# Will this change to a Trainium2 kernel pass its check?

The kernel runs 3 model parts in a row (internvit, dcn, santa) on the 8 cores of one Trainium2 chip. It is written with Tile and Bass and kept as a source tree under src/, which a build step joins into one file. The check builds it, runs it in the instruction-level simulator with the race detector on, and compares the outputs with a reference. The source before the change passes.

## The change

~~~diff
--- a/src/common/norms.py
+++ b/src/common/norms.py
@@ -1,4 +1,4 @@
-from src.common.kinds import ACT, ALU, repeat
+from src.common.kinds import ACT, ALU
 from src.common.tables import LN_EXP
 def row_stats(nc, stats, x, parts, mv=None, width=512):
     for j in parts:
@@ -12,35 +12,4 @@
     nc.scalar.activation(out, scratch, ACT.Exp, scale=-0.5)
 def center_scale(nc, out, x, mean, inv):
     nc.vector.tensor_scalar(out, x, mean, inv, ALU.subtract, ALU.mult)
-class ColumnNorm:
-    def __init__(self, env, x, ps, inv, center, square, eps, group=8):
-        self.env, self.nc, self.x, self.ps, self.inv, self.eps = env, env.nc, x, ps, inv, eps
-        self.center, self.square = center, square
-        self.chunks = x.shape[1]
-        self.groups = [slice(g, g + group) for g in range(0, self.chunks, group)]
-        self.weights = env.consts.mean[self.chunks * 128][:]
-    def _mean(self, i, x, chunks):
-        for c in range(chunks.start, chunks.stop):
-            last = self.nc.tensor.matmul(self.ps[:, i, :], self.weights, x[:, c, :], start=c == 0, stop=c == self.chunks - 1)
-        return last
-    def mean(self):
-        return [self._mean(0, self.x, g) for g in self.groups][-1]
-    def squares(self, engine="act"):
-        for g in self.groups:
-            mean, c, sq = repeat(self.ps[:, 0, :], 1, g.stop - g.start), self.center[:, g, :], self.square[:, g, :]
-            self.nc.vector.tensor_sub(c, self.x[:, g, :], mean)
-            if engine == "act":
-                self.nc.scalar.activation(sq, c, ACT.Square)
-            else:
-                self.nc.vector.tensor_mul(sq, c, c)
-    def variance(self):
-        for g in self.groups:
-            self._mean(1, self.square, g)
-        rstd(self.env, self.inv[:, 0, :], self.ps[:, 1, :], self.eps, self.inv[:, 1, :])
-    def gain(self, gain):
-        for g in self.groups:
-            self.nc.vector.tensor_mul(self.center[:, g, :], self.center[:, g, :], gain[:, g, :])
-    def scale(self, out, tokens=slice(None)):
-        inv = repeat(self.inv[:, 0, tokens], 1, self.chunks)
-        self.nc.vector.tensor_mul(out, self.center[:, :, tokens], inv)
 
--- a/src/common/rows.py
+++ b/src/common/rows.py
@@ -5,12 +5,12 @@
 def blocks(n):
     return [slice(i, min(i + 32, n)) for i in range(0, n, 32)]
 class Far:
-    def __init__(self, name, rows, width, start=0):
-        self.name, self.rows, self.width, self.start, self.tensor = name, rows, width, start, None
+    def __init__(self, name, rows, width, start=0, gap=0):
+        self.name, self.rows, self.width, self.start, self.gap, self.tensor = name, rows, width, start, gap, None
     def __call__(self, env):
         if self.tensor is None:
-            self.tensor = env.nc.dram_tensor(f"{self.name}_far", [self.rows, self.width], BF16)
-        return self.tensor[:, :]
+            self.tensor = env.nc.dram_tensor(f"{self.name}_far", [self.rows, self.width + self.gap], BF16)
+        return self.tensor[:, : self.width]
     def store(self, env, out):
         env.nc.sync.dma_start(out=out[self.start : self.start + self.rows, :], in_=self(env))
 class FarRows:
--- /dev/null
+++ b/src/common/spread.py
@@ -0,0 +1,7 @@
+def split(env, parts, rows):
+    env.nc.vector.tensor_copy(parts[:, 0], rows)
+    env.nc.vector.tensor_sub(parts[:, 1], rows, parts[:, 0])
+def spread(env, out, parts):
+    for i, part in enumerate(parts):
+        env.nc.tensor.matmul(out, env.consts.ones[:], part, start=i == 0, stop=i == 1)
+
--- a/src/internvit/back.py
+++ b/src/internvit/back.py
@@ -1,5 +1,4 @@
 from src.common import warm
-from src.common.tables import LN_EXP
 from src.internvit import finish, mlp
 from src.internvit.front import Project
 def send_part(env, half):
@@ -7,24 +6,35 @@
 def first_half(env):
     banks = env.banks.ids("iv_mlp")
     second, up = Project(env, 1, env.banks.ring("iv_second")), mlp.Up(env, 0, banks)
-    up.multiply(0, range(0, 4))
+    up.multiply(0)
+    up.multiply(1)
+    up.spread(banks[4:6])
+    for m in (0, 1):
+        up.norm(m)
+    up.multiply(2)
+    up.multiply(3)
     second.project(0)
     second.project(1)
-    up.multiply(0, range(4, 8))
-    second.center()
-    up.multiply(1, range(0, 5))
+    for m in (2, 3):
+        up.norm(m)
     second.send()
-    up.multiply(1, range(5, 8))
-    for m in range(4):
-        if m > 1:
-            up.multiply(m)
-        up.gelu(m)
-    mlp.down(env, 0, banks[5:] + banks[:5])
+    env.stream.enter("iv_down0", depth=8, after=["iv_xgall1"], upto="sa_wup_7")
+    mlp.down(env, 0, banks[5:] + banks[:5], range(0, 4))
+    second.mean()
+    mlp.down(env, 0, banks[:4], range(4, 8))
     send_part(env, 0)
+    second.variance()
+    second.keep()
 def second_half(env):
     banks = env.banks.ids("iv_mlp")
-    mlp.up(env, 1, banks[1:])
-    env.tables.use(LN_EXP)
+    up = mlp.Up(env, 1, banks[1:])
+    up.multiply(0)
+    up.multiply(1)
+    up.spread((banks[5], banks[0]))
+    up.multiply(2)
+    up.multiply(3)
+    for m in range(4):
+        up.norm(m)
     finish.scale(env, 0, finish.total(env, 0, env.banks.ring("iv_small")))
     env.exchange.gather(env.sb["dcn_xT"][:], env.sb["iv_yT0"][:], "R p c t -> S p R c t")
     mlp.down(env, 1, banks)
--- a/src/internvit/finish.py
+++ b/src/internvit/finish.py
@@ -8,5 +8,5 @@
     accumulate(env.nc, ps[:].rearrange("p c t -> p (c t)"), pairs)
     return ps
 def scale(env, half, ps):
-    add_scaled(env, "internvit_ls_m", ps, env.sb[f"iv_xbb{half}"], env.sb[f"iv_yT{half}"], range(CHUNKS))
+    add_scaled(env, env.vectors.cols("internvit_ls_m"), ps, env.sb[f"iv_xbb{half}"], env.sb[f"iv_yT{half}"], range(CHUNKS))
 
--- a/src/internvit/fold.py
+++ b/src/internvit/fold.py
@@ -1,11 +1,15 @@
+from src.common.kinds import ALU
 from src.common.matmul import accumulate
 from src.internvit.config import CHUNKS
-def bias_column(env):
-    env.nc.vector.tensor_copy(env.sb["iv_bm"][:], env.vectors.cols("internvit_b_m"))
-def bias(env, ring):
-    nc, sb, vec = env.nc, env.sb, env.vectors
-    ps = ring.next([128, 4])
+def columns(env):
+    for i, name in enumerate(("g_m", "b_m")):
+        env.nc.vector.tensor_copy(env.sb["iv_gb"][:, :, i], env.vectors.cols(f"internvit_{name}"))
+def coefficients(env, ring):
+    nc, coef = env.nc, env.sb["iv_coef"]
+    ps = ring.next([128, 4, 2])
     for m in range(4):
-        accumulate(nc, ps[:, m : m + 1], [(env.stream.chunk("iv_wup", c)[:, m * 128 : (m + 1) * 128], sb["iv_bm"][:, c : c + 1]) for c in range(CHUNKS)])
-    nc.vector.tensor_add(sb["iv_bup"][:], ps[:], vec.cols("internvit_b_up"))
+        cols = slice(m * 128, (m + 1) * 128)
+        accumulate(nc, ps[:, m, :], [(env.stream.chunk("iv_wup", c)[:, cols], env.sb["iv_gb"][:, c, :]) for c in range(CHUNKS)])
+    nc.vector.tensor_scalar(coef[:, :, 0], ps[:, :, 0], -1.0, None, ALU.mult)
+    nc.vector.tensor_add(coef[:, :, 1], ps[:, :, 1], env.vectors.cols("internvit_b_up"))
 
--- a/src/internvit/front.py
+++ b/src/internvit/front.py
@@ -7,14 +7,17 @@
     def project(self, part):
         self.ps.append(self.ring.next([128, 4, 64]))
         proj.project(self.env, self.half, self.ps[part], part)
-    def center(self):
-        self.norm = proj.Norm(self.env, self.half, self.ring)
-        self.norm.center()
     def send(self):
-        self.norm.scale()
         sb, half = self.env.sb, self.half
-        self.env.exchange.gather(sb[f"iv_h2all{half}"][:], sb[f"iv_h2{half}"][:], "R p c t -> S p R c t")
-        proj.keep(self.env, half, self.ps)
+        self.env.exchange.gather(sb[f"iv_xgall{half}"][:], sb[f"iv_xg{half}"][:], "R p c t -> S p R c t")
+        proj.keep(self.env, half, self.ps, "xb", "x1")
+    def mean(self):
+        self.statistics = proj.Statistics(self.env, self.half, self.ring)
+        self.statistics.mean()
+    def variance(self):
+        self.statistics.variance()
+    def keep(self):
+        proj.keep(self.env, self.half, self.ps, "xbb", "xbb")
 def vectors(env, ring):
     for page in (0, 1):
         env.vectors.turn(page, ring)
@@ -64,21 +67,24 @@
     sb = env.sb
     env.exchange.scatter(sb[f"iv_mixr{half}"][:], sb["iv_mixT"][:, half])
     if half == 0:
-        env.stream.enter("iv_attend0", depth=8, after=["iv_mixr0"], upto="dcn_wd3_7")
+        env.stream.enter("iv_attend0", depth=8, after=["iv_mixr0"], upto="dcn_wd3_2")
     else:
-        env.stream.enter("iv_up0", depth=8, after=["iv_h2all0", "iv_mixr1"], upto="sa_wup_7")
+        env.stream.enter("iv_up0", depth=8, after=["iv_mixr1"], upto="sa_wup_4")
+def send_first(env, first):
+    first.send()
+    env.stream.enter("iv_attend0", depth=8, after=["iv_xgall0"], upto="dcn_wd3_5")
 def attention(env, units, steps, folds):
     first = Project(env, 0, units)
     steps |= {
         6: [lambda: vectors(env, units)],
-        7: [lambda: proj.scaled_biases(env), lambda: fold.bias_column(env)],
+        7: [lambda: proj.scaled_biases(env), lambda: fold.columns(env)],
         17: [lambda: send_mix(env, 0)],
         20: [lambda: proj.residual(env, 0, units)],
         22: [lambda: first.project(0)],
-        23: [lambda: first.project(1)],
-        25: [first.center],
-        27: [first.send],
-        28: [lambda: proj.residual(env, 1, units)],
+        23: [lambda: first.project(1), lambda: send_first(env, first)],
+        25: [first.mean],
+        27: [first.variance],
+        28: [first.keep, lambda: proj.residual(env, 1, units)],
     }
     for k in range(TICKS):
         units.tick(k)
@@ -86,9 +92,7 @@
             step()
     units.finish()
     send_mix(env, 1)
-    warm.keep(env, env.banks.ids("iv_warm")[0], 6, env.sb["iv_mixT"][:, 0])
-    fold.bias(env, units)
-    warm.keep(env, env.banks.ids("iv_warm")[0], 13, env.sb["iv_mixT"][:, 0])
+    fold.coefficients(env, units)
     for step in folds:
         step()
 
--- a/src/internvit/mlp.py
+++ b/src/internvit/mlp.py
@@ -1,5 +1,8 @@
 from src.common import evac
+from src.common.kinds import ALU
+from src.common.matmul import accumulate
 from src.common.pipeline import Group
+from src.common.spread import spread
 from src.internvit.config import CHUNKS
 ALL = slice(None)
 def weights(env, name):
@@ -8,30 +11,30 @@
     def __init__(self, env, half, banks):
         self.env, self.half = env, half
         self.ps = [env.banks.take(b, [128, 512]) for b in banks[:4]]
-    def multiply(self, m, chunks=range(CHUNKS)):
-        h2 = self.env.sb[f"iv_h2all{self.half}"]
-        for c in chunks:
-            lhsT = self.env.stream.chunk("iv_wup", c)[:, m * 128 : (m + 1) * 128]
-            self.env.nc.tensor.matmul(self.ps[m][:], lhsT, h2[:, :, c, :], start=c == 0, stop=c == CHUNKS - 1)
-    def gelu(self, m):
-        evac.gelu(self.env, self.env.sb[f"iv_hid{self.half}_{m}"][:], self.ps[m][:], self.env.sb["iv_bup"][:, m : m + 1])
-def up(env, half, banks):
-    sb = env.sb
-    h2, groups = sb[f"iv_h2all{half}"], []
-    for m in range(4):
-        pairs = [(env.stream.chunk("iv_wup", c)[:, m * 128 : (m + 1) * 128], h2[:, :, c, :]) for c in range(CHUNKS)]
-        out, bias = sb[f"iv_hid{half}_{m}"][:], sb["iv_bup"][:, m : m + 1]
-        groups.append(Group([128, 512], [(ALL, pairs)], "act", lambda ps, out=out, bias=bias: evac.gelu(env, out, ps, bias), out))
-    env.pipeline.run(f"iv_up{half}", groups, banks, weights(env, "iv_wup") + [h2[:]], [sb["iv_bup"][:]])
-def down(env, half, banks):
+    def multiply(self, m):
+        xg = self.env.sb[f"iv_xgall{self.half}"]
+        cols = slice(m * 128, (m + 1) * 128)
+        accumulate(self.env.nc, self.ps[m][:], [(self.env.stream.chunk("iv_wup", c)[:, cols], xg[:, :, c, :]) for c in range(CHUNKS)])
+    def spread(self, banks):
+        env = self.env
+        for k, (name, bank) in enumerate(zip(("iv_mean", "iv_inv_m"), banks)):
+            ps = env.banks.take(bank, [128, 8, 64])
+            spread(env, ps[:], [env.sb[f"iv_stats{self.half}"][:, :, i, k, :] for i in (0, 1)])
+            env.nc.scalar.copy(env.sb[name][:], ps[:].rearrange("p r t -> p (r t)"))
+    def norm(self, m):
+        sb, pre = self.env.sb, self.env.sb[f"iv_pre{m % 2}"][:]
+        self.env.nc.vector.scalar_tensor_tensor(pre, sb["iv_mean"][:], sb["iv_coef"][:, m, 0:1], self.ps[m][:], ALU.mult, ALU.add)
+        self.env.nc.vector.tensor_mul(pre, pre, sb["iv_inv_m"][:])
+        evac.gelu(self.env, sb[f"iv_hid{self.half}_{m}"][:], pre, sb["iv_coef"][:, m, 1:2])
+def down(env, half, banks, chunks=range(CHUNKS)):
     nc, sb = env.nc, env.sb
     part, groups = sb[f"iv_part{half}"], []
     hid = [sb[f"iv_hid{half}_{k}"][:] for k in range(4)]
-    for n in range(CHUNKS):
+    for n in chunks:
         pairs = [(env.stream.chunk("iv_wdown", k)[:, n * 128 : (n + 1) * 128], hid[k]) for k in range(4)]
         engine, out = "act" if n % 2 else "dve", part[:, :, n, :]
         def empty(ps, engine=engine, out=out):
             return evac.copy(nc, engine, out, ps.rearrange("p (s t) -> p s t", t=64))
         groups.append(Group([128, 512], [(ALL, pairs)], engine, empty, part[:]))
-    env.pipeline.run(f"iv_down{half}", groups, banks, weights(env, "iv_wdown") + hid)
+    env.pipeline.run(f"iv_down{half}_{chunks.start}", groups, banks, weights(env, "iv_wdown") + hid)
 
--- a/src/internvit/plan.py
+++ b/src/internvit/plan.py
@@ -34,8 +34,13 @@
         Buf("iv_own", [64, 2, 1024], BF16, "load", "iv_proj0"),
         Buf("iv_lsb_a", [128, 8], F32, "load", "iv_proj1"),
         Buf("iv_lsb_m", [128, 8], F32, "load", "iv_proj1"),
-        Buf("iv_bm", [128, 8], BF16, "iv_attend0", "iv_proj1"),
-        Buf("iv_bup", [128, 4], F32, "iv_norm", "iv_up1"),
+        Buf("iv_lsg", [128, 8], F32, "load", "iv_proj1"),
+        Buf("iv_gb", [128, 8, 2], BF16, "iv_attend0", "iv_proj1"),
+        Buf("iv_coef", [128, 4, 2], F32, "iv_proj0", "iv_up1"),
+        Buf("iv_mean", [128, 512], F32, "iv_up0", "iv_up1"),
+        Buf("iv_inv_m", [128, 512], F32, "iv_up0", "iv_up1"),
+        Buf("iv_pre0", [128, 512], F32, "iv_up0", "iv_up1"),
+        Buf("iv_pre1", [128, 512], F32, "iv_up0", "iv_up1"),
     ]
     out += [Buf("iv_inv", [128, 2, 512], F32, "iv_attend0", "iv_proj0")]
     out += [Buf(f"iv_pt{i}", [128, 512], BF16, "iv_values", "iv_proj0") for i in range(4)]
@@ -52,12 +57,15 @@
     out += halves("iv_mixr", [128, 8, 64], BF16, ("iv_values", "iv_values"), ("iv_proj0", "iv_up0"))
     out += halves("iv_xb", [128, 8, 64], F32, ("iv_attend0", "iv_attend0"), normed)
     out += halves("iv_xbb", [128, 8, 64], F32, ("iv_attend0", "iv_attend0"), ("iv_finish0", "dcn_first"))
+    out += halves("iv_xbg", [128, 8, 64], F32, ("iv_attend0", "iv_attend0"), ("iv_proj0", "iv_up0"))
     out += halves("iv_x1", [128, 8, 64], BF16, proj, normed)
     out += halves("iv_c", [128, 8, 64], BF16, proj, normed)
     out += halves("iv_sq", [128, 8, 64], BF16, proj, normed)
-    out += halves("iv_inv_m", [128, 2, 64], F32, proj, normed)
-    out += halves("iv_h2", [128, 8, 64], BF16, proj, down)
-    out += halves("iv_h2all", [128, 8, 8, 64], BF16, ("iv_values", "iv_proj1"), up)
+    out += halves("iv_row", [1, 3, 64], F32, proj, normed)
+    out += halves("iv_parts", [1, 2, 2, 64], BF16, proj, down)
+    out += halves("iv_stats", [1, 8, 2, 2, 64], BF16, ("iv_values", "iv_proj1"), up)
+    out += halves("iv_xg", [128, 8, 64], BF16, proj, down)
+    out += halves("iv_xgall", [128, 8, 8, 64], BF16, ("iv_values", "iv_proj1"), up)
     for m in range(4):
         out += [Buf(f"iv_hid{b}_{m}", [128, 512], BF16, up[b], down[b]) for b in (0, 1)]
     out += halves("iv_part", [128, 8, 8, 64], BF16, down, ("iv_up1", "dcn_deep2"))
--- a/src/internvit/proj.py
+++ b/src/internvit/proj.py
@@ -1,6 +1,7 @@
 from src.common.kinds import ALU, BF16, repeat
 from src.common.matmul import accumulate
-from src.common.norms import ColumnNorm
+from src.common.norms import rstd
+from src.common.spread import split
 from src.common.tokens import OWN
 from src.common.transpose import turn
 from src.internvit.config import CHUNKS, EPS
@@ -8,36 +9,46 @@
     nc, sb, vec = env.nc, env.sb, env.vectors
     nc.vector.tensor_mul(sb["iv_lsb_a"][:], vec.cols("internvit_ls_a"), vec.cols("internvit_b_o"))
     nc.vector.tensor_mul(sb["iv_lsb_m"][:], vec.cols("internvit_ls_m"), vec.cols("internvit_b_down"))
+    nc.vector.tensor_mul(sb["iv_lsg"][:], vec.cols("internvit_ls_a"), vec.cols("internvit_g_m"))
 def residual(env, half, ring):
     nc, sb = env.nc, env.sb
     ps = ring.next([128, CHUNKS, OWN], BF16)
     for c in range(CHUNKS):
         turn(env, ps[:, c, :], sb["iv_own"][:, half, c * 128 : (c + 1) * 128])
-    nc.vector.tensor_add(sb[f"iv_xb{half}"][:], ps[:], repeat(sb["iv_lsb_a"][:], 2, OWN))
-    nc.vector.tensor_add(sb[f"iv_xbb{half}"][:], sb[f"iv_xb{half}"][:], repeat(sb["iv_lsb_m"][:], 2, OWN))
+    xb = sb[f"iv_xb{half}"][:]
+    nc.vector.tensor_add(xb, ps[:], repeat(sb["iv_lsb_a"][:], 2, OWN))
+    nc.vector.tensor_mul(sb[f"iv_xbg{half}"][:], xb, env.vectors.spread("internvit_g_m", OWN))
+    nc.vector.tensor_add(sb[f"iv_xbb{half}"][:], xb, repeat(sb["iv_lsb_m"][:], 2, OWN))
 def project(env, half, ps, part):
     chunks = range(part * CHUNKS // 2, (part + 1) * CHUNKS // 2)
     for m in chunks:
         pairs = [(env.stream.chunk("iv_wo", r)[:, m * 128 : (m + 1) * 128], env.sb[f"iv_mixr{half}"][:, r, :]) for r in range(8)]
         accumulate(env.nc, ps[:, m - chunks.start, :], pairs)
-    add_scaled(env, "internvit_ls_a", ps, env.sb[f"iv_xb{half}"], env.sb[f"iv_x1{half}"], chunks)
-def keep(env, half, parts):
-    xbb, n = env.sb[f"iv_xbb{half}"], CHUNKS // 2
+    add_scaled(env, env.sb["iv_lsg"][:], ps, env.sb[f"iv_xbg{half}"], env.sb[f"iv_xg{half}"], chunks)
+def keep(env, half, parts, x, out):
+    n = CHUNKS // 2
     for i, ps in enumerate(parts):
-        add_scaled(env, "internvit_ls_a", ps, xbb, xbb, range(i * n, (i + 1) * n))
+        add_scaled(env, env.vectors.cols("internvit_ls_a"), ps, env.sb[f"iv_{x}{half}"], env.sb[f"iv_{out}{half}"], range(i * n, (i + 1) * n))
 def add_scaled(env, gain, ps, x, out, chunks):
     for i, m in enumerate(chunks):
-        env.nc.vector.scalar_tensor_tensor(out[:, m, :], ps[:, i, :], env.vectors.col(gain, m), x[:, m, :], ALU.mult, ALU.add)
-class Norm:
+        env.nc.vector.scalar_tensor_tensor(out[:, m, :], ps[:, i, :], gain[:, m : m + 1], x[:, m, :], ALU.mult, ALU.add)
+class Statistics:
     def __init__(self, env, half, ring):
-        x1, c, sq, inv, self.h2 = (env.sb[f"iv_{n}{half}"][:] for n in ("x1", "c", "sq", "inv_m", "h2"))
-        self.columns = ColumnNorm(env, x1, ring.next([128, 2, OWN]), inv, c, sq, EPS)
-        self.gain = env.vectors.spread("internvit_g_m", OWN)
-    def center(self):
-        self.columns.mean()
-        self.columns.squares("dve")
-    def scale(self):
-        self.columns.variance()
-        self.columns.gain(self.gain)
-        self.columns.scale(self.h2)
+        self.env, self.half, self.ps = env, half, ring.next([128, 2, OWN])
+        self.x1, self.c, self.sq, self.row, self.parts = (env.sb[f"iv_{n}{half}"][:] for n in ("x1", "c", "sq", "row", "parts"))
+        self.weights = env.consts.mean[CHUNKS * 128][:]
+    def _mean(self, i, x):
+        for c in range(CHUNKS):
+            self.env.nc.tensor.matmul(self.ps[:, i, :], self.weights, x[:, c, :], start=c == 0, stop=c == CHUNKS - 1)
+    def mean(self):
+        self._mean(0, self.x1)
+        self.env.nc.vector.tensor_sub(self.c, self.x1, repeat(self.ps[:, 0, :], 1, CHUNKS))
+        self.env.nc.vector.tensor_mul(self.sq, self.c, self.c)
+    def variance(self):
+        env, sb, half = self.env, self.env.sb, self.half
+        self._mean(1, self.sq)
+        env.nc.scalar.copy(self.row[:, 0], self.ps[0:1, 0, :])
+        rstd(env, self.row[:, 1], self.ps[0:1, 1, :], EPS, self.row[:, 2])
+        split(env, self.parts, self.row[:, 0:2])
+        env.exchange.gather(sb[f"iv_stats{half}"][:], self.parts, "R p i k t -> S p R i k t")
 
--- a/src/results.py
+++ b/src/results.py
@@ -3,7 +3,7 @@
 from src.common.rows import Far, FarRows, PairedRows
 from src.common.tokens import CUTS
 from src.santa.config import PAIR
-FAR = {"y0_1": Far("y0_1", 512, 1024, 512), "y1": Far("y1", 512, 2048), "y2": Far("y2", 192, 2048)}
+FAR = {"y0_1": Far("y0_1", 512, 1024, 512), "y1": Far("y1", 512, 2048, gap=32), "y2": Far("y2", 192, 2048)}
 Y0 = (PairedRows("y0_0", 1024), FarRows(FAR["y0_1"], 1024, CUTS[1]))
 Y1 = FarRows(FAR["y1"], 1024, CUTS[0], rows=128, split=True)
 Y2 = [FarRows(FAR["y2"], 512, [(0, PAIR, 0)], rows=PAIR, split=True, part=i, parts=2, at=64 * i) for i in (0, 1)]
--- a/src/santa/norm.py
+++ b/src/santa/norm.py
@@ -1,5 +1,6 @@
 from src.common import halves
 from src.common.kinds import repeat
+from src.common.spread import split, spread
 from src.dcn.norm import sides
 from src.santa.config import EPS, HALF, MINE, OWN, PAIR
 def tokens(env, chunks=slice(None)):
@@ -38,14 +39,10 @@
     def combine(self):
         mine, other = (self.sb["sa_statsr"][:, h::2].rearrange("p q k t -> p k q t") for h in (0, 1))
         halves.combine(self.env, self.rows[:, 0], self.rows[:, 1], self.sb["sa_scratch"][:], mine, other, EPS)
-        high, low = self.parts[:, 0], self.parts[:, 1]
-        self.nc.vector.tensor_copy(high, self.rows[:])
-        self.nc.vector.tensor_sub(low, self.rows[:], high)
+        split(self.env, self.parts[:], self.rows[:])
     def spread(self, ring):
         ps = ring.next([128, 2, 4, PAIR])
-        for i in (0, 1):
-            rhs = self.parts[:, i].rearrange("p k q t -> p (k q t)")
-            self.nc.tensor.matmul(ps[:].rearrange("p k q t -> p (k q t)"), self.env.consts.ones[:], rhs, start=i == 0, stop=i == 1)
+        spread(self.env, ps[:].rearrange("p k q t -> p (k q t)"), [self.parts[:, i].rearrange("p k q t -> p (k q t)") for i in (0, 1)])
         self.nc.vector.tensor_copy(self.sb["sa_inv"][:], ps[:, 0])
         self.nc.vector.tensor_copy(self.sb["sa_total"][:], ps[:, 1])
 
--- a/src/schedule.py
+++ b/src/schedule.py
@@ -52,10 +52,10 @@
 def layers(env):
     sb, meet = env.sb, env.exchange.open
     units, steps = front.keys_and_values(env)
-    with meet([sb[n][:] for n in ("iv_mixr0", "iv_mixr1", "iv_h2all0")], 3, "first"):
+    with meet([sb[n][:] for n in ("iv_mixr0", "iv_xgall0", "iv_stats0", "iv_mixr1")], 4, "first"):
         folds = [lambda: dcn_first.fold(env, "dcn_wd1"), lambda: dcn_first.fold(env, "dcn_wc0"), lambda: dcn_first.bias_plus_one(env)]
         front.attention(env, units, steps, folds)
-    with meet([sb[n][:] for n in ("iv_h2all1", "iv_recv0")], 2, "second"):
+    with meet([sb[n][:] for n in ("iv_xgall1", "iv_stats1", "iv_recv0")], 3, "second"):
         back.first_half(env)
     with meet([sb[n][:] for n in ("dcn_xT", "iv_recv1", "dcn_hid1r", "dcn_x1r")], 4, "third"):
         back.second_half(env)
~~~

## Review

The diff adds buffers with string lifetimes to src/internvit/plan.py and replaces iv_h2all, iv_h2 and iv_bup. Where is Buf defined, and where are phases such as iv_up0 entered?

~~~text
$ grep -rnE 'class Buf|Buf\b.*import|def enter|\.enter\(|phase|PHASES|arena' src
src/internvit/front.py:67:        env.stream.enter("iv_attend0", depth=8, after=["iv_mixr0"], upto="dcn_wd3_7")
src/internvit/front.py:69:        env.stream.enter("iv_up0", depth=8, after=["iv_h2all0", "iv_mixr1"], upto="sa_wup_7")
src/internvit/plan.py:1:from src.common.arena import Buf
src/schedule.py:4:from src.common.arena import Arena
src/schedule.py:27:        pool = stack.enter_context(tc.tile_pool(name="arena", bufs=1))
src/schedule.py:41:    env.stream.enter("load", depth=8, upto="dcn_wc1_15")
src/dcn/flow.py:22:    env.stream.enter("dcn_deep2", depth=8, behind="third left", upto="sa_wdown_3")
src/dcn/plan.py:1:from src.common.arena import Buf
src/common/arena.py:7:class Buf:
src/common/arena.py:50:    assert plan.lateness < float("inf"), "arena: no plan fits"
src/common/stream.py:2:from src.common.arena import Buf
src/common/stream.py:30:    def enter(self, stage, depth=1, behind=None, after=(), upto=None):
src/common/rows.py:1:from src.common.arena import Buf
src/common/consts.py:1:from src.common.arena import Buf
src/common/vectors.py:1:from src.common.arena import Buf
src/common/env.py:10:    def __init__(self, tc, ins, outs, arena, banks):
src/common/env.py:12:        self.sb, self.banks = arena, banks
src/common/env.py:19:        self.consts = Consts(tc.nc, arena)
src/santa/flow.py:13:    env.stream.enter("sa_norm", depth=8, after=["sa_hall"])
src/santa/plan.py:1:from src.common.arena import Buf
src/build.py:3:The modules import each other as usual, by full path: "from src.common.arena import place", "from src.common import arena".
~~~

The result places class Buf at line 7 of src/common/arena.py and an assertion on a plan at line 50 of it; the phase names come from files such as src/schedule.py. How does src/common/arena.py choose the address of each buffer?

~~~text
$ cat -n src/common/arena.py | sed -n '1,80p'
1	import random
2	from src.common.kinds import size_of
3	ALIGN = 64
4	SMALL = 2048
5	PROLOGUE = 3
6	LIMIT = 207 * 1024
7	class Buf:
8	    def __init__(self, name, shape, dtype, first, last, need=None, early=None):
9	        self.name, self.shape, self.dtype, self.first, self.last = name, list(shape), dtype, first, last
10	        self.need, self.early = need, early
11	    def bytes(self):
12	        n = size_of(self.dtype)
13	        for d in self.shape[1:]:
14	            n *= d
15	        return -(-n // ALIGN) * ALIGN
16	class Plan:
17	    def __init__(self, bufs, stages, seed):
18	        self.at = {s: i for i, s in enumerate(stages)}
19	        self.stages = stages
20	        self.placed, self.offset, self.born = [], {}, {}
21	        fixed, rng = [b for b in bufs if b.first is not None], random.Random(seed)
22	        rng.shuffle(fixed)
23	        weight = {b.name: b.bytes() * rng.uniform(1, 8) for b in fixed}
24	        fixed.sort(key=lambda b: (self.at[b.last] < PROLOGUE, -weight[b.name]))
25	        fits = all(self.put(b, self.at[b.first]) for b in fixed)
26	        born, self.lateness = 0, 0 if fits else float("inf")
27	        for b in bufs if fits else ():
28	            if b.first is None:
29	                tries = range(max(born, self.at[b.early]), self.at[b.need] + 1)
30	                born = next((s for s in tries if self.put(b, s)), len(stages))
31	                self.lateness += born * b.bytes() if born < len(stages) else float("inf")
32	    def put(self, b, born):
33	        last, n = self.at[b.last], b.bytes()
34	        assert born <= last, b.name
35	        busy = sorted((o, o + m) for o, m, lo, hi in self.placed if lo <= last and born <= hi)
36	        gaps, end = [], 0
37	        for o, e in busy + [(LIMIT, LIMIT)]:
38	            if o - end >= n:
39	                gaps.append((end, o))
40	            end = max(end, e)
41	        if not gaps:
42	            return False
43	        small = n < SMALL and b.first is not None
44	        spot = gaps[-1][1] - n if small else gaps[0][0] if b.first is None else min(gaps, key=lambda g: g[1] - g[0])[0]
45	        self.placed.append((spot, n, born, last))
46	        self.offset[b.name], self.born[b.name] = spot, self.stages[born]
47	        return True
48	def best_plan(bufs, stages, tries=200):
49	    plan = min((Plan(bufs, stages, seed) for seed in range(tries)), key=lambda p: p.lateness)
50	    assert plan.lateness < float("inf"), "arena: no plan fits"
51	    return plan
52	class Arena:
53	    def __init__(self, pool, stages, bufs):
54	        self.pool = pool
55	        self.bufs = {b.name: b for b in bufs}
56	        assert len(self.bufs) == len(bufs), "two buffers of one name"
57	        self.plan = best_plan(bufs, stages)
58	        self.tiles = {}
59	    def __getitem__(self, name):
60	        if name not in self.tiles:
61	            b = self.bufs[name]
62	            self.tiles[name] = self.pool.tile(b.shape, b.dtype, name=name, tag=name, offset=self.plan.offset[name])
63	        return self.tiles[name]
~~~

Buffers can share bytes when their stage ranges do not meet (lines 32 to 47), and line 62 asks the pool for a tile at that fixed offset; the ordering behind a former owner was not shown. What stage order, pools and exchanges does src/schedule.py set, a file that the diff itself changes?

~~~text
$ cat -n src/schedule.py | sed -n '1,80p'
1	from contextlib import ExitStack
2	from src import results
3	from src.common import consts, vectors
4	from src.common.arena import Arena
5	from src.common.banks import Banks
6	from src.common.env import Env
7	from src.common.kinds import ENG, PSUM
8	from src.common.tables import LN_EXP
9	from src.dcn import config as dcn_config
10	from src.dcn import first as dcn_first
11	from src.dcn import flow as dcn_flow
12	from src.dcn import plan as dcn_plan
13	from src.dcn import weights as dcn_weights
14	from src.internvit import back, front, qkv
15	from src.internvit import config as iv_config
16	from src.internvit import plan as iv_plan
17	from src.internvit import weights as iv_weights
18	from src.santa import config as sa_config
19	from src.santa import flow as sa_flow
20	from src.santa import plan as sa_plan
21	from src.santa import weights as sa_weights
22	STAGES = ["load", "iv_norm", "iv_values", "iv_attend0", "iv_proj0", "iv_proj1", "iv_up0", "iv_down0"]
23	STAGES += ["iv_up1", "iv_finish0", "iv_down1", "dcn_first", "dcn_deep2", "dcn_cross1", "dcn_deep3", "dcn_join"]
24	STAGES += ["sa_norm", "sa_up", "sa_down", "sa_finish"]
25	def run(tc, ins, outs):
26	    with ExitStack() as stack:
27	        pool = stack.enter_context(tc.tile_pool(name="arena", bufs=1))
28	        psum = stack.enter_context(tc.tile_pool(name="banks", bufs=1, space=PSUM))
29	        weights = iv_weights.weights(ins) + dcn_weights.weights(ins) + sa_weights.weights(ins)
30	        bufs = consts.buffers(STAGES[0], STAGES[-1]) + vectors.buffers(STAGES[0], STAGES[-1])
31	        bufs += iv_plan.buffers() + dcn_plan.buffers() + sa_plan.buffers() + results.buffers()
32	        bufs += [b for w in weights for b in w.buffers()]
33	        env = Env(tc, ins, outs, Arena(pool, STAGES, bufs), Banks(psum, iv_plan.BANKS, dcn_plan.BANKS, sa_plan.BANKS))
34	        env.stream.add(iv_weights.first_loads(ins), weights)
35	        stack.enter_context(tc.manual_schedule(engines={ENG.PE, ENG.Activation, ENG.DVE, ENG.Pool, ENG.SP}))
36	        setup(env)
37	        layers(env)
38	def setup(env):
39	    env.tables.use(LN_EXP)
40	    env.rank.on(env.nc.scalar)
41	    env.stream.enter("load", depth=8, upto="dcn_wc1_15")
42	    iv_weights.early_vectors(env)
43	    qkv.prepare(env)
44	    for page, prefix, names in (
45	        (0, "internvit", iv_config.VECTORS),
46	        (0, "dcn", dcn_config.VECTORS),
47	        (1, "dcn", dcn_config.MORE_VECTORS),
48	        (1, "santa", sa_config.VECTORS),
49	    ):
50	        for v in names:
51	            env.vectors.load(page, f"{prefix}_{v}", env.ins[f"{prefix}_{v}"][:], env.nc.gpsimd)
52	def layers(env):
53	    sb, meet = env.sb, env.exchange.open
54	    units, steps = front.keys_and_values(env)
55	    with meet([sb[n][:] for n in ("iv_mixr0", "iv_mixr1", "iv_h2all0")], 3, "first"):
56	        folds = [lambda: dcn_first.fold(env, "dcn_wd1"), lambda: dcn_first.fold(env, "dcn_wc0"), lambda: dcn_first.bias_plus_one(env)]
57	        front.attention(env, units, steps, folds)
58	    with meet([sb[n][:] for n in ("iv_h2all1", "iv_recv0")], 2, "second"):
59	        back.first_half(env)
60	    with meet([sb[n][:] for n in ("dcn_xT", "iv_recv1", "dcn_hid1r", "dcn_x1r")], 4, "third"):
61	        back.second_half(env)
62	        y0 = dcn_flow.columns(env)
63	    env.order.mark("third left", env.exchange.left)
64	    with meet([sb[n][:] for n in ("dcn_hid2s", "dcn_statsr", "sa_hall", "sa_statsr")] + [results.FAR["y0_1"](env)], 5, "fourth"):
65	        spread = sa_flow.tokens(env, y0, *dcn_flow.tokens(env))
66	    with meet([sb[n][:] for n in ("sa_recv0", "sa_recv1")] + [results.FAR[n](env) for n in ("y1", "y2")], 5, "fifth"):
67	        sa_flow.perceptron(env, spread)
~~~

The diff calls env.stream.enter with iv_attend0, iv_down0 and iv_up0, new after lists and new upto bounds, and the first search placed enter at line 30 of src/common/stream.py. Which waits do after, upto and depth set?

~~~text
$ cat -n src/common/stream.py | sed -n '1,80p'
1	from collections import Counter
2	from src.common.arena import Buf
3	from src.common.kinds import BF16
4	RING = 8
5	class Weight:
6	    def __init__(self, name, w, need, last, per=1, early="load", folded=None):
7	        self.name, self.w, self.per = name, w, per
8	        self.k, self.n = w.shape
9	        self.early, self.need, self.last, self.folded = early, need, last, folded
10	    def buffers(self):
11	        n, shape, whole = self.k // 128 // self.per, [128, self.per, self.n], (self.last, self.need)
12	        ends = [(self.folded, self.folded) if self.folded and 2 * i >= n else whole for i in range(n)]
13	        return [Buf(f"{self.name}_{i}", shape, BF16, None, *ends[i], self.early) for i in range(n)]
14	    def loads(self):
15	        rows = 128 * self.per
16	        for i in range(self.k // rows):
17	            yield f"{self.name}_{i}", self.w[i * rows : (i + 1) * rows, :].rearrange("(c p) n -> p c n", p=128)
18	class Stream:
19	    def __init__(self, env):
20	        self.env = env
21	        self.sems = [env.tc.alloc_semaphore(f"stream{i}") for i in range(RING)]
22	        self.turn = 0
23	        self.waiting, self.per = [], {}
24	    def add(self, first, weights):
25	        self.per = {w.name: w.per for w in weights}
26	        self.waiting = first + [load for w in weights for load in w.loads()]
27	    def chunk(self, name, c):
28	        per = self.per[name]
29	        return self.env.sb[f"{name}_{c // per}"][:, c % per, :]
30	    def enter(self, stage, depth=1, behind=None, after=(), upto=None):
31	        plan, names = self.env.sb.plan, [name for name, _ in self.waiting]
32	        n = next((i for i, name in enumerate(names) if name == upto or plan.at[plan.born[name]] > plan.at[stage]), len(names))
33	        now, self.waiting = self.waiting[:n], self.waiting[n:]
34	        if now:
35	            self.issue([(self.env.sb[name][:], src) for name, src in now], depth, behind, [self.env.sb[n][:] for n in after], f"stream_{now[0][0]}")
36	    def issue(self, loads, depth, behind, after, name):
37	        nc, counts, flying, done = self.env.nc, Counter(), [], {}
38	        with self.env.tc.tile_critical(name=name, done=done) as section:
39	            if behind:
40	                self.env.order.hold(section, behind)
41	            if after:
42	                nc.sync.keepalive_nop([nc.sync.lower_ap(ap) for ap in after])
43	            for out, src in loads:
44	                if len(flying) >= depth:
45	                    nc.sync.wait_ge(*flying[-depth])
46	                sem = self.sems[self.turn % RING]
47	                self.turn += 1
48	                counts[sem.num] += 16
49	                flying.append((sem, counts[sem.num]))
50	                nc.sync.dma_start(out=out, in_=src).then_inc(sem, 16)
51	                done[flying[-1]] = [out, *after]
52	                after = []
~~~

Line 32 of src/common/stream.py stops a batch at upto or at a weight born after the stage, and lines 41 and 42 put a keepalive_nop on the after tiles on SP ahead of the batch's loads; src/schedule.py lines 22 to 24 order the stages. Which last stages do normed, proj, up and down name in src/internvit/plan.py, and do they cover iv_x1, iv_c, iv_sq and iv_lsg under the new order?

~~~text
$ cat -n src/internvit/plan.py | sed -n '1,80p'
1	from src.common.arena import Buf
2	from src.common.kinds import BF16, F32
3	BANKS = {
4	    "iv_warm": (0,),
5	    "iv_turned": (4, 5, 6, 7),
6	    "iv_qkv": (2, 3),
7	    "iv_early_scores": (0, 1),
8	    "iv_scores": (0, 1, 2, 3),
9	    "iv_shifted": (4, 5),
10	    "iv_mixed": (6, 7),
11	    "iv_mlp": (0, 1, 2, 3, 4, 5),
12	    "iv_small": (6, 7),
13	    "iv_second": (6, 7, 4),
14	    "y0_0": (6, 4, 0, 1),
15	    "y0_1": (7,),
16	}
17	def halves(name, shape, dtype, first, last):
18	    return [Buf(f"{name}{b}", shape, dtype, first[b], last[b]) for b in (0, 1)]
19	def buffers():
20	    out = [
21	        Buf("iv_h", [128, 4, 1024], BF16, "iv_norm", "iv_norm"),
22	        Buf("iv_stats", [128, 8, 2, 6], F32, "iv_norm", "iv_norm"),
23	        Buf("iv_mv", [128, 8, 2], F32, "iv_norm", "iv_norm"),
24	        Buf("iv_rstd", [128, 8, 2], F32, "iv_norm", "iv_norm"),
25	        Buf("iv_hT", [128, 8, 1024], BF16, "iv_norm", "iv_values"),
26	        Buf("iv_wq", [128, 8, 128], BF16, "load", "iv_norm"),
27	        Buf("iv_wk", [128, 8, 128], BF16, "load", "iv_norm"),
28	        Buf("iv_wv", [128, 8, 128], BF16, "load", "iv_values"),
29	        Buf("iv_rows", [128, 128], BF16, "load", "iv_values"),
30	        Buf("iv_early_raw", [128, 16], BF16, "load", "iv_norm"),
31	        Buf("iv_early", [128, 16], F32, "load", "iv_norm"),
32	        Buf("iv_v", [128, 8, 256], BF16, "load", "iv_proj0"),
33	        Buf("iv_mixT", [128, 2, 8, 64], BF16, "iv_attend0", "iv_down0"),
34	        Buf("iv_own", [64, 2, 1024], BF16, "load", "iv_proj0"),
35	        Buf("iv_lsb_a", [128, 8], F32, "load", "iv_proj1"),
36	        Buf("iv_lsb_m", [128, 8], F32, "load", "iv_proj1"),
37	        Buf("iv_bm", [128, 8], BF16, "iv_attend0", "iv_proj1"),
38	        Buf("iv_bup", [128, 4], F32, "iv_norm", "iv_up1"),
39	    ]
40	    out += [Buf("iv_inv", [128, 2, 512], F32, "iv_attend0", "iv_proj0")]
41	    out += [Buf(f"iv_pt{i}", [128, 512], BF16, "iv_values", "iv_proj0") for i in range(4)]
42	    out += [Buf(f"iv_tops{u}", [128, 4, 2], F32, "load", "iv_proj0") for u in range(4)]
43	    out += [Buf(f"iv_x{t}", [128, 1024], BF16, "load", "iv_norm") for t in range(8)]
44	    for h in (0, 1):
45	        out += [
46	            Buf(f"iv_q{h}", [128, 1024], BF16, "load", "iv_proj0"),
47	            Buf(f"iv_k{h}", [128, 1024], BF16, "load", "iv_proj0"),
48	            Buf(f"iv_max{h}", [128, 4, 65], BF16, "load", "iv_proj0"),
49	        ]
50	    proj, up, down, finish = (("iv_proj0", "iv_proj1"), ("iv_up0", "iv_up1"), ("iv_down0", "iv_down1"), ("iv_finish0", "dcn_first"))
51	    normed = ("iv_proj0", "iv_down0")
52	    out += halves("iv_mixr", [128, 8, 64], BF16, ("iv_values", "iv_values"), ("iv_proj0", "iv_up0"))
53	    out += halves("iv_xb", [128, 8, 64], F32, ("iv_attend0", "iv_attend0"), normed)
54	    out += halves("iv_xbb", [128, 8, 64], F32, ("iv_attend0", "iv_attend0"), ("iv_finish0", "dcn_first"))
55	    out += halves("iv_x1", [128, 8, 64], BF16, proj, normed)
56	    out += halves("iv_c", [128, 8, 64], BF16, proj, normed)
57	    out += halves("iv_sq", [128, 8, 64], BF16, proj, normed)
58	    out += halves("iv_inv_m", [128, 2, 64], F32, proj, normed)
59	    out += halves("iv_h2", [128, 8, 64], BF16, proj, down)
60	    out += halves("iv_h2all", [128, 8, 8, 64], BF16, ("iv_values", "iv_proj1"), up)
61	    for m in range(4):
62	        out += [Buf(f"iv_hid{b}_{m}", [128, 512], BF16, up[b], down[b]) for b in (0, 1)]
63	    out += halves("iv_part", [128, 8, 8, 64], BF16, down, ("iv_up1", "dcn_deep2"))
64	    out += halves("iv_recv", [128, 8, 512], BF16, ("iv_proj1", "iv_up1"), finish)
65	    out += [Buf("iv_yT0", [128, 8, 64], BF16, "iv_finish0", "dcn_deep2"), Buf("iv_yT1", [128, 8, 64], BF16, "dcn_first", "dcn_cross1")]
66	    return out
~~~

normed ends at iv_proj0 and iv_down0, so iv_x11, iv_c1 and iv_sq1 reach iv_down0; the diff's iv_lsg and iv_gb end at iv_proj1, yet back.py and front.py read them after the iv_up0 batch is issued. Which lines of the Tile library treat a tile at an explicit offset, its overlap with others, and its release?

~~~text
$ grep -rnE 'offset.*(overlap|release|tile)|overlap.*(tile|release|alloc)|released? tile|def (tile|release|_release|add_release|wait_release)|use.after.release|after.*release' lib/concourse
(library or docs, not printed)
~~~

That search is over the library; the other open side is the gathers, where the diff lists iv_xgall1, iv_stats1, iv_recv0 while back.py sends iv_recv0 before iv_stats1. Where are iv_wo, iv_wup and iv_wdown given a last stage?

~~~text
$ grep -rnE 'Weight\(|class |def (open|gather|scatter|next|take|ring|ids|left|run|keys_and_values|tick|finish)|gate|remote|wait_ge|\.clear|then_inc' src
src/internvit/proj.py:31:class Norm:
src/internvit/norm_in.py:40:class Turned:
src/internvit/mlp.py:7:class Up:
src/internvit/front.py:4:class Project:
src/internvit/front.py:21:def keys_and_values(env):
src/internvit/weights.py:11:        Weight("iv_wo", ins["internvit_w_o"], "iv_proj0", "iv_up0"),
src/internvit/weights.py:12:        Weight("iv_wup", ins["internvit_w_up"], "iv_up0", "iv_up1", per=2),
src/internvit/weights.py:13:        Weight("iv_wdown", ins["internvit_w_down"], "iv_down0", "iv_down1"),
src/internvit/scores.py:13:class Attention:
src/internvit/scores.py:42:    def gather_values(self, tick):
src/internvit/scores.py:57:    def next(self, shape, dtype=F32):
src/internvit/scores.py:59:    def tick(self, k):
src/internvit/scores.py:75:    def finish(self):
src/internvit/back.py:33:def finish_second(env):
src/internvit/qkv.py:15:class Heads:
src/internvit/qkv.py:24:class Values:
src/schedule.py:25:def run(tc, ins, outs):
src/dcn/norm.py:10:class Norm:
src/dcn/weights.py:4:    first = [Weight(f"dcn_w{n}", ins[f"dcn_w_{n}"], "dcn_first", "dcn_first", per=4, folded="iv_proj1") for n in FIRST]
src/dcn/weights.py:5:    return first + [Weight(f"dcn_w{n}", ins[f"dcn_w_{n}"], stage, stage, per) for n, stage, per in REST]
src/common/arena.py:7:class Buf:
src/common/arena.py:16:class Plan:
src/common/arena.py:52:class Arena:
src/common/banks.py:3:class Banks:
src/common/banks.py:9:    def take(self, bank, shape, dtype=F32):
src/common/banks.py:16:    def ids(self, use):
src/common/banks.py:18:    def ring(self, use):
src/common/banks.py:20:class Ring:
src/common/banks.py:23:    def next(self, shape, dtype=F32):
src/common/stream.py:5:class Weight:
src/common/stream.py:18:class Stream:
src/common/stream.py:45:                    nc.sync.wait_ge(*flying[-depth])
src/common/stream.py:50:                nc.sync.dma_start(out=out, in_=src).then_inc(sem, 16)
src/common/tables.py:3:class Tables:
src/common/order.py:3:class Order:
src/common/routes.py:5:class Route:
src/common/rows.py:7:class Far:
src/common/rows.py:16:class FarRows:
src/common/rows.py:37:class PairedRows:
src/common/rank.py:4:class Rank:
(77 lines in all)
~~~

The first library search pointed to lines 3614 to 3713 of lib/concourse/tile_autobufs.py, where a check on live tiles that overlap and a derivation of reuse after release stand; the search of src showed iv_wo alive until iv_up0. What does the library do when the bytes of a tile read later, such as iv_lsg of the diff, go to a tile already written?

~~~text
$ cat -n lib/concourse/tile_autobufs.py | sed -n '3570,3649p'
(library or docs, not printed)
~~~

Lines 3592 to 3619 assert, for tiles that autobufs places, that none lands on bytes a live tile still occupies; whether that covers this pool's explicit offsets was not shown. Hazards so far: iv_lsg and iv_gb after iv_up0, gather order in the second section, PSUM ring reuse before first.keep, and the padded y1 tensor. Several modules, such as stream.py and banks.py, are named after fields of env, so: does env.exchange match arrivals to the open list by order or by tile?

~~~text
$ cat -n src/common/exchange.py | sed -n '1,80p'
1	from contextlib import contextmanager
2	from src.common.rank import CORES, GROUP
3	from src.common.routes import Route, arms
4	class Exchange:
5	    def __init__(self, tc):
6	        self.tc, self.cc, self.left = tc, None, None
7	    @contextmanager
8	    def open(self, landing, transfers, stream):
9	        with self.tc.collective(replica_groups=GROUP, shared_outs=landing, sems=transfers + 1, stream=stream) as self.cc:
10	            self.used, self.sources, self.counted = 0, [], 0
11	            yield
12	            assert self.used == transfers, (self.used, transfers)
13	            if len(self.sources) > self.counted:
14	                self.leave()
15	    def leave(self):
16	        new, self.counted = self.sources[self.counted :], len(self.sources)
17	        inc = len(new) * self.tc.nc.gpsimd.remote_dma_broadcast_local_sem_inc
18	        self.left = self.cc.wait_inc(self.cc.sems[0], inc, acquire_for_writing=new, block_collective=True)
19	    def next_sem(self):
20	        self.used += 1
21	        return self.cc.sems[self.used]
22	    def _broadcast(self, out, mine, **form):
23	        sem = self.next_sem()
24	        inc = self.cc.remote_dma_broadcast_einops(out, mine, remote_sem=sem, local_sem=self.cc.sems[0], **form)
25	        self.sources.append(mine)
26	        self.cc.wait_inc(sem, inc, acquire=[out])
27	    def gather(self, out, mine, pattern="R p f -> S p R f"):
28	        self._broadcast(out, mine, repeat=pattern)
29	    def scatter(self, out, mine, pattern="R p S f -> S p R f"):
30	        self._broadcast(out, mine, rearrange=pattern)
31	    def swap(self, landing, mine, slots=False):
32	        sem = self.next_sem()
33	        for arm, rank in arms(self.tc):
34	            to, out = Route(arm, rank ^ 1), landing[:, rank % 2, :] if slots else landing
35	            self.cc.remote_dma(out, mine, remote_sem=sem, pid=to.pid, routing_id=to.routing_id, dma_engine_mask=to.engines)
36	            self.cc.wait_inc(sem, Route(arm, rank, rank ^ 1).engines.bit_count(), acquire=[landing])
37	    def send_to_zero(self, pieces, whole):
38	        sem = self.next_sem()
39	        for arm, rank in arms(self.tc):
40	            to = Route(arm, 0)
41	            for out, mine in pieces(rank):
42	                self.cc.remote_dma(out, mine, remote_sem=sem, pid=to.pid, routing_id=to.routing_id, dma_engine_mask=to.engines)
43	            if rank == 0:
44	                arrivals = [Route(arm, 0, sender).engines.bit_count() * len(list(pieces(sender))) for sender in range(CORES)]
45	                self.cc.wait_inc(sem, sum(arrivals), acquire=[whole])
~~~

Each gather takes its own semaphore by call order and acquires its own tile (lines 19 to 30), so exchange.py does not match arrivals by their place in the landing list; four and three transfers match the diff's calls. Do other files still use what the diff removes, and which other buffers start or end at iv_up0, iv_down0 or iv_proj1, where iv_lsg ends?

~~~text
$ grep -rnE 'ColumnNorm|import.*add_scaled|add_scaled\(|proj\.Norm|mlp\.up\(|fold\.bias|iv_bup|iv_inv_m|"iv_(up0|down0|proj1)"|tables\.use|FAR\[' src
src/internvit/proj.py:3:from src.common.norms import ColumnNorm
src/internvit/proj.py:23:    add_scaled(env, "internvit_ls_a", ps, env.sb[f"iv_xb{half}"], env.sb[f"iv_x1{half}"], chunks)
src/internvit/proj.py:27:        add_scaled(env, "internvit_ls_a", ps, xbb, xbb, range(i * n, (i + 1) * n))
src/internvit/proj.py:28:def add_scaled(env, gain, ps, x, out, chunks):
src/internvit/proj.py:34:        self.columns = ColumnNorm(env, x1, ring.next([128, 2, OWN]), inv, c, sq, EPS)
src/internvit/mlp.py:17:        evac.gelu(self.env, self.env.sb[f"iv_hid{self.half}_{m}"][:], self.ps[m][:], self.env.sb["iv_bup"][:, m : m + 1])
src/internvit/mlp.py:23:        out, bias = sb[f"iv_hid{half}_{m}"][:], sb["iv_bup"][:, m : m + 1]
src/internvit/mlp.py:25:    env.pipeline.run(f"iv_up{half}", groups, banks, weights(env, "iv_wup") + [h2[:]], [sb["iv_bup"][:]])
src/internvit/front.py:11:        self.norm = proj.Norm(self.env, self.half, self.ring)
src/internvit/front.py:69:        env.stream.enter("iv_up0", depth=8, after=["iv_h2all0", "iv_mixr1"], upto="sa_wup_7")
src/internvit/front.py:74:        7: [lambda: proj.scaled_biases(env), lambda: fold.bias_column(env)],
src/internvit/front.py:90:    fold.bias(env, units)
src/internvit/plan.py:33:        Buf("iv_mixT", [128, 2, 8, 64], BF16, "iv_attend0", "iv_down0"),
src/internvit/plan.py:35:        Buf("iv_lsb_a", [128, 8], F32, "load", "iv_proj1"),
src/internvit/plan.py:36:        Buf("iv_lsb_m", [128, 8], F32, "load", "iv_proj1"),
src/internvit/plan.py:37:        Buf("iv_bm", [128, 8], BF16, "iv_attend0", "iv_proj1"),
src/internvit/plan.py:38:        Buf("iv_bup", [128, 4], F32, "iv_norm", "iv_up1"),
src/internvit/plan.py:50:    proj, up, down, finish = (("iv_proj0", "iv_proj1"), ("iv_up0", "iv_up1"), ("iv_down0", "iv_down1"), ("iv_finish0", "dcn_first"))
src/internvit/plan.py:51:    normed = ("iv_proj0", "iv_down0")
src/internvit/plan.py:52:    out += halves("iv_mixr", [128, 8, 64], BF16, ("iv_values", "iv_values"), ("iv_proj0", "iv_up0"))
src/internvit/plan.py:58:    out += halves("iv_inv_m", [128, 2, 64], F32, proj, normed)
src/internvit/plan.py:60:    out += halves("iv_h2all", [128, 8, 8, 64], BF16, ("iv_values", "iv_proj1"), up)
src/internvit/plan.py:64:    out += halves("iv_recv", [128, 8, 512], BF16, ("iv_proj1", "iv_up1"), finish)
src/internvit/fold.py:10:    nc.vector.tensor_add(sb["iv_bup"][:], ps[:], vec.cols("internvit_b_up"))
src/internvit/finish.py:4:from src.internvit.proj import add_scaled
src/internvit/finish.py:11:    add_scaled(env, "internvit_ls_m", ps, env.sb[f"iv_xbb{half}"], env.sb[f"iv_yT{half}"], range(CHUNKS))
src/internvit/weights.py:11:        Weight("iv_wo", ins["internvit_w_o"], "iv_proj0", "iv_up0"),
src/internvit/weights.py:12:        Weight("iv_wup", ins["internvit_w_up"], "iv_up0", "iv_up1", per=2),
src/internvit/weights.py:13:        Weight("iv_wdown", ins["internvit_w_down"], "iv_down0", "iv_down1"),
src/internvit/back.py:26:    mlp.up(env, 1, banks[1:])
src/internvit/back.py:27:    env.tables.use(LN_EXP)
src/schedule.py:22:STAGES = ["load", "iv_norm", "iv_values", "iv_attend0", "iv_proj0", "iv_proj1", "iv_up0", "iv_down0"]
src/schedule.py:39:    env.tables.use(LN_EXP)
src/schedule.py:64:    with meet([sb[n][:] for n in ("dcn_hid2s", "dcn_statsr", "sa_hall", "sa_statsr")] + [results.FAR["y0_1"](env)], 5, "fourth"):
src/schedule.py:66:    with meet([sb[n][:] for n in ("sa_recv0", "sa_recv1")] + [results.FAR[n](env) for n in ("y1", "y2")], 5, "fifth"):
src/dcn/weights.py:4:    first = [Weight(f"dcn_w{n}", ins[f"dcn_w_{n}"], "dcn_first", "dcn_first", per=4, folded="iv_proj1") for n in FIRST]
src/common/evac.py:16:    env.tables.use(GELU)
src/common/softmax.py:8:    env.tables.use(LN_EXP)
src/common/softmax.py:12:    env.tables.use(LN_EXP)
src/common/norms.py:10:    env.tables.use(LN_EXP)
(48 lines in all)
~~~

The printed lines show ColumnNorm imported in src/internvit/proj.py and add_scaled called there and in finish.py, all rewritten by the diff; eight lines were cut off, so the buffer list is incomplete. The first half takes PSUM from units until first.keep at tick 28, and an earlier search placed next and tick in src/internvit/scores.py: can ticks 23 to 28 reuse its banks?

~~~text
$ cat -n src/internvit/scores.py | sed -n '10,88p'
10	LEAST = {4: 1, 12: 2, 20: 3}
11	SHIFT = {5: 1, 13: 2, 21: 3}
12	DIVIDE = {9: 0, 17: 1, 25: 2}
13	class Attention:
14	    def __init__(self, env):
15	        self.env, self.nc, self.sb = env, env.nc, env.sb
16	        self.plain, self.shifted, self.mixed = (env.banks.ring(f"iv_{use}") for use in ("scores", "shifted", "mixed"))
17	        self.scores, self.acc, self.rows = {}, {}, {}
18	    def row_maxima(self, u, i, b):
19	        half, h = UNITS[u]
20	        q, k, t = self.sb[f"iv_q{h}"], self.sb[f"iv_k{h}"], 4 * half + i
21	        ps = self.plain.next([128, 512])
22	        self.nc.tensor.matmul(ps[:], q[:, t * 128 : (t + 1) * 128], k[:, b * 512 : (b + 1) * 512], start=True, stop=True)
23	        softmax.row_max(self.nc, self.sb[f"iv_tops{u}"][:, i, b : b + 1], ps[:])
24	    def least(self, u):
25	        softmax.minus_max(self.nc, self.sb[f"iv_max{UNITS[u][1]}"][:, :, 64:65], self.sb[f"iv_tops{u}"][:])
26	    def turn_maxima(self, u):
27	        ps = self.rows[u] = self.plain.next([65, 4, 128])
28	        for i in range(4):
29	            self.nc.tensor.matmul(ps[:, i, :], self.sb[f"iv_max{UNITS[u][1]}"][:, i, :], self.env.consts.identity[:], start=True, stop=True)
30	    def shift(self, u):
31	        half, h = UNITS[u]
32	        ps = self.rows.pop(u)
33	        self.nc.scalar.copy(self.sb[f"iv_q{h}"][64:65, half * 512 : (half + 1) * 512], ps[64:65].rearrange("p i n -> p (i n)"))
34	    def shifted_scores(self, tick):
35	        u, t = divmod(tick, 8)
36	        half, h = UNITS[u]
37	        ps = self.scores[tick] = self.shifted.next([128, 512])
38	        lhsT, rhs = self.sb[f"iv_k{h}"][:, t * 128 : (t + 1) * 128], self.sb[f"iv_q{h}"][:, half * 512 : (half + 1) * 512]
39	        self.nc.tensor.matmul(ps[:], lhsT, rhs, start=True, stop=True)
40	    def weights(self, tick):
41	        softmax.weights(self.env, self.sb[f"iv_pt{tick % 4}"][:], self.scores.pop(tick)[:], SCALE)
42	    def gather_values(self, tick):
43	        u, t = divmod(tick, 8)
44	        h = UNITS[u][1]
45	        if t == 0:
46	            self.acc[u] = self.mixed.next([128, 512])
47	        lhsT = self.sb["iv_v"][:, t, 128 * h : 128 * h + 128]
48	        self.nc.tensor.matmul(self.acc[u][:], lhsT, self.sb[f"iv_pt{tick % 4}"][:], start=t == 0, stop=t == 7)
49	    def divide(self, u):
50	        half, h = UNITS[u]
51	        acc, inv = self.acc.pop(u), self.sb["iv_inv"]
52	        mine, sums = slice(64 * h, 64 * h + 64), slice(64 - 64 * h, 128 - 64 * h)
53	        softmax.inverse(self.env, inv[mine, 0, :], acc[sums, :], inv[mine, 1, :])
54	        for first, n, row in CUTS[half]:
55	            out = self.sb["iv_mixT"][mine, half, :, first : first + n]
56	            self.nc.vector.tensor_mul(out, pick(acc[mine, :], half, first, n, row), pick(inv[mine, 0, :], half, first, n, row))
57	    def next(self, shape, dtype=F32):
58	        return self.plain.next(shape, dtype)
59	    def tick(self, k):
60	        self.weights(k)
61	        if k in SHIFT:
62	            self.shift(SHIFT[k])
63	        if k in DIVIDE:
64	            self.divide(DIVIDE[k])
65	        if k + 1 < TICKS:
66	            self.shifted_scores(k + 1)
67	        if k in LEAST:
68	            self.least(LEAST[k])
69	        for piece in MAXIMA.get(k, []):
70	            self.row_maxima(*piece)
71	        if k:
72	            self.gather_values(k - 1)
73	        if k in LEAST:
74	            self.turn_maxima(LEAST[k])
75	    def finish(self):
76	        self.gather_values(TICKS - 1)
77	        self.divide(3)
~~~

Line 58 draws from plain, a ring over banks 0 to 3; after tick 20 the diff draws residual, two projections and the mean, and keep precedes the next draw, though the MAXIMA table was not shown. The first library search pointed to lines 111 to 174 of lib/concourse/tile_rust.pyi: does a tile at an explicit offset wait for the release of the tile below it?

~~~text
$ cat -n lib/concourse/tile_rust.pyi | sed -n '100,179p'
(library or docs, not printed)
~~~

The stub shows that tile takes an offset but not how its release is enforced, so that question stays open. Gather counts, the ring draws before first.keep and the lifetimes of iv_x11, iv_c1 and iv_sq1 read as sound. What does the check report for iv_lsg, which ends at iv_proj1 in the plan but is read after iv_up0 tiles are written?

## Verdict

1. The change moves normalisation behind the up product and delays half 1's projection until after up.multiply and up.norm of columns 0 and 1.
2. Exchange: each gather takes its own semaphore by call order (exchange.py:19-30); four and three calls match the new counts. exchange.py does not match arrivals by their place in the landing list.
3. PSUM: units draws from banks 0 to 3 (scores.py:57); residual, two projections and the mean are the draws of half 0 that the diff shows from tick 20 up to first.keep. The MAXIMA table was not read. Half 1's projection and statistics use banks 6, 7 and 4; its residual draws from units.
4. Lifetimes: normed reaches iv_down0 for half 1 (plan.py:51), covering iv_x11, iv_c1, iv_sq1 and iv_xb1. iv_wo and iv_mixr1 reach iv_up0.
5. Old projections took their gain from env.vectors. Now project reads iv_lsg, whose range is load to iv_proj1, while second.project runs after the iv_up0 batch and after writes of iv_mean, iv_inv_m, iv_pre0 and iv_pre1, all starting at iv_up0. arena.py:35 lets any of them share its bytes, and arena.py:62 fixes the offset.
6. If iv_mean or iv_pre0 shares them, its write must wait for iv_lsg's last read, which stands later on DVE behind up.norm: a cycle. A weight load could likewise block SP.
7. Open: actual offsets, library handling of the overlap, the one-partition gather and the y1 gap. The iv_lsg overlap weighs most; deadlock is likely, not proved.

Forecast: deadlock.

## The check

~~~text
tile_stack_internvit_dcn_santa.py: 52 modules, 1669 lines
E   concourse.bass_interp.DeadlockException: Deadlock detected!
E   Tile iv_mean_1264 (needed by I-1265, InstTensorCopy from src/internvit/mlp.py:23) is waiting for a slot of tag 'iv_mean' (without tag= or offset=, a tile's tag is its name) of pool 'arena' (bufs=1); live tiles on the bytes of that tag's free slots: iv_lsg_816.
E   Tile bank5_104_1405 (needed by I-9475, InstRemoteWaitInc from src/common/pipeline.py:16) is waiting for a slot of tag 'bank5' of pool 'banks' (bufs=1); all of that tag's slots are held by bank5_101_1266.
E   If the tiles on a line above must be live at the same time, raise bufs= for their tag or give some of them another tag.
E   If tiles on the same bytes must be live at the same time, give one of them other bytes, for example with offset= or a larger ring window.
Core 0 deadlocked waiting for tile slot iv_mean_1264 (space=SB, bytes=262144, tag=Some("iv_mean_arena_95")) in I-1265
Core 0 deadlocked waiting for tile slot bank5_104_1405 (space=PSUM, bytes=262144, tag=Some("bank5_banks_98")) in I-9475
(cores stuck: [0]; every core's waits and its program are in check.log)
1 failed
~~~

## Finding the cause

The check did report a deadlock: iv_mean, written from mlp.py line 23 in Up.spread, waits for a slot whose bytes iv_lsg still holds. Does a range for iv_lsg that reaches iv_up0, the stage in which second.project reads it, keep those bytes apart and let the build and the comparison pass?

In src/internvit/plan.py the change gives iv_lsg the range load to iv_proj1 and iv_mean the range iv_up0 to iv_up1, so src/common/arena.py line 35 sees no overlap and may place both on the same bytes. In first_half of src/internvit/back.py, up.spread writes iv_mean on the scalar engine, up.norm reads it on DVE, and the later second.project reads iv_lsg on DVE through add_scaled. iv_mean thus waits for the release of iv_lsg, whose last reader stands behind readers of iv_mean on DVE. The wait on bank5 in the message likely follows from the same stall. The line that set it off is the iv_lsg entry ending at iv_proj1.

~~~diff
--- a/src/internvit/plan.py
+++ b/src/internvit/plan.py
@@ -34,7 +34,7 @@
         Buf("iv_own", [64, 2, 1024], BF16, "load", "iv_proj0"),
         Buf("iv_lsb_a", [128, 8], F32, "load", "iv_proj1"),
         Buf("iv_lsb_m", [128, 8], F32, "load", "iv_proj1"),
-        Buf("iv_lsg", [128, 8], F32, "load", "iv_proj1"),
+        Buf("iv_lsg", [128, 8], F32, "load", "iv_up0"),
         Buf("iv_gb", [128, 8, 2], BF16, "iv_attend0", "iv_proj1"),
         Buf("iv_coef", [128, 4, 2], F32, "iv_proj0", "iv_up1"),
         Buf("iv_mean", [128, 512], F32, "iv_up0", "iv_up1"),
~~~

With iv_lsg alive through iv_up0, the planner must keep it apart from iv_mean, iv_inv_m, iv_pre0, iv_pre1 and the half 0 hidden tiles, so the reported cycle should disappear. The check likely passes; the moved placement of other small buffers is the remaining risk.

~~~text
tile_stack_internvit_dcn_santa.py: 52 modules, 1669 lines
Relative error of output 0 in the simulator: 2.886e-03
Relative error of output 1 in the simulator: 4.900e-03
Relative error of output 2 in the simulator: 5.467e-03
1 passed
~~~

## Why

In src/internvit/plan.py the change let iv_lsg end at iv_proj1 while iv_mean starts at iv_up0, so line 35 of src/common/arena.py allowed both the same bytes. In first_half of src/internvit/back.py, up.spread writes iv_mean and up.norm reads it on DVE ahead of second.project's reads of iv_lsg on DVE. The write of iv_mean waited for iv_lsg, whose last read stood behind that norm: the build's deadlock message names iv_mean waiting on bytes where iv_lsg was live. Extending iv_lsg to iv_up0, the only edit, made the check pass. The runs do not isolate the wait on bank5, nor show whether another placement with the short range would pass.

In these runs, a declared range ending before iv_lsg's last read failed when iv_mean, used ahead of that read, lay on its bytes; a range covering the read held.

Read before the verdict: src/common/arena.py:1-80, src/schedule.py:1-80, src/common/stream.py:1-80, src/internvit/plan.py:1-80, lib/concourse/tile_autobufs.py:3570-3649, src/common/exchange.py:1-80, src/internvit/scores.py:10-88, lib/concourse/tile_rust.pyi:100-179.
